# Will this change to a Trainium2 kernel pass its check?

The kernel runs 3 model parts in a row (loftr, citri, dsdec) on the 8 cores of one Trainium2 chip. It is written with Tile and Bass and kept as a source tree under src/, which a build step joins into one file. The check builds it, runs it in the instruction-level simulator with the race detector on, and compares the outputs with a reference. The source before the change passes.

## The change

~~~diff
--- a/src/dsdec/load.py
+++ b/src/dsdec/load.py
@@ -13,9 +13,9 @@
 def early(k):
     return by_heads(k, "w_uk") + whole(k, "w_kv", "dsdec_w_kv") + halves(k, "w_qd", "dsdec_w_q")
 def middle(k):
-    return by_heads(k, "w_uv") + halves(k, "w_gate", "dsdec_w_gate") + whole(k, "w_od", "dsdec_w_o")
+    return by_heads(k, "w_uv") + halves(k, "w_gate", "dsdec_w_gate")
 def late(k):
-    return halves(k, "w_upd", "dsdec_w_up")
+    return whole(k, "w_od", "dsdec_w_o") + halves(k, "w_upd", "dsdec_w_up")
 def last(k):
     down, at, out = k.ins["dsdec_w_down"][:, :].rearrange("(r x) n -> x r n", r=8), 0, []
     for m, size in enumerate(PIECES):
--- a/src/dsdec/run.py
+++ b/src/dsdec/run.py
@@ -3,7 +3,7 @@
 from src.common.names import ACT
 from src.common.sync import Section
 from src.dsdec import absorb, cache, context, ffn, fresh, merge, project, scores
-PIECES = range(12, 15)
+PIECES = range(10, 15)
 LATS = " ".join(f"lat{b}" for b in range(6))
 def turn_cache(k, name, numbers, engines=("act", "dve")):
     with Section(k, name, **cache.touched(numbers, engines)) as s:
@@ -16,14 +16,14 @@
         absorb.fill(k, s, *names)
 def query(k):
     with Section(k, "dsdec_query",
-                 pe="ones land_hsum parts w_sq mean16 squeezed w_ex sqT ident hT1 w_qd0 w_qd1 w_kv qn ukT qnT qr lat5 "
+                 pe="ones land_hsum parts w_sq mean16 squeezed w_ex sqT ident hT1 w_qd0 w_qd1 w_kv qn ukT qnT qr lat4 "
                     "b0 b1 b2 b3 b4 b5 b6 b7",
                  act="vecs2 squeezed gate xdT sqT qnT msg_q latT b1 b2 b5 b6",
                  dve="parts mean vecs2 mean16 gate gls y48 x48 xdT hT1 small qn kvs turns qc qs qr msg_q b0 b1 b3 b4 b7",
                  pool="small half") as s:
         last, gate = pool.run(k, s)
         s.early(last, "w_down0 w_down1 w_down2 w_down3")
-        cache.piece(k, s, 11, "act", bank=2)
+        cache.piece(k, s, 9, "act", bank=2)
         warm.spin(k, 3, bank=5)
         absorb.run(k, s, *project.run(k, s, finish.kept(k, s, gate)))
 def wait_for_queries(k):
--- a/src/loftr/norm_in.py
+++ b/src/loftr/norm_in.py
@@ -24,8 +24,8 @@
         affine = turn.affine_act if c > 1 else turn.affine_dve
         marks.append(affine(k, s, out[:, c, :], views[c // 2][:, c % 2, :], of(k, gain, c), of(k, bias, c)))
     return marks[1], marks[3]
-def run(k, s, *vectors):
-    a, b = normed(k, s, k["xa"][:, :], k["xb"][0:SIDE, :], k["xna"][:, :], k["xnb"][0:SIDE, :])
-    wait(k.nc.scalar, *vectors)
+def first(k, s, a, b, *vectors):
+    for engine in (k.nc.scalar, k.nc.vector):
+        wait(engine, *vectors)
     return turned(k, s, k["xna"], k["xnb"], k["hT"], "loftr_g_a", "loftr_b_a", (0, 1), a, b)
 
--- a/src/loftr/run.py
+++ b/src/loftr/run.py
@@ -4,6 +4,7 @@
 from src.common.sync import Section
 from src.dsdec import cache
 from src.loftr import attn_out, handover, keys, mix, mlp, norm_in, query, state
+from src.loftr.config import SIDE
 def front(k):
     with Section(k, "loftr_front",
                  pe="ones vec_rows tap_rows xna xnb hT ident pick bias w_k w_v ka kb vxa vxb b0 b1 b2 b3 b4 b5 b6 b7",
@@ -12,12 +13,14 @@
                  pool="stat_a stat_b half") as s:
         warm.prime(k, s, ACT.Exp)
         warm.spin(k, 8, bank=6)
+        normed = norm_in.normed(k, s, k["xa"][:, :], k["xb"][0:SIDE, :], k["xna"][:, :], k["xnb"][0:SIDE, :])
         early = vectors.turn(k, s, vectors.FIRST, "vec_rows", "vecs", 7)
-        warm.spin(k, 6, bank=6)
+        warm.spin(k, 5, bank=6)
+        keys.biases(k)
+        warm.spin(k, 7, bank=6)
+        ready = norm_in.first(k, s, *normed, early)
+        warm.spin(k, 2, bank=6)
         s.early(vectors.turn(k, s, vectors.TAPS, "tap_rows", "taps", 7, early), "taps")
-        keys.biases(k)
-        warm.spin(k, 4, bank=6)
-        ready = norm_in.run(k, s, early)
         warm.spin(k, 2, bank=6)
         keys.run(k, s, ready)
 def queries(k):
@@ -25,7 +28,7 @@
         query.run(k, s)
 def middle(k):
     with Section(k, "loftr_middle",
-                 pe="land_state ident sx qT mixa mixb mixT xa xb pick bias x2na x2nb h2T hidT xT_lo xT_hi un lat4 lat5 ones vec_rows2 "
+                 pe="land_state ident sx qT mixa mixb mixT xa xb pick bias x2na x2nb h2T hidT xT_lo xT_hi un lat3 lat4 ones vec_rows2 "
                     "b0 b1 b2 b3 b4 b5 b6 b7",
                  act="primed half sx mixT x2a x2b vecs h2T hidT xT_hi edges cstat un hTc vecs2 latT b0 b1 b2 b3 b4 b5 b6 b7",
                  dve="sx inv mixa mixb mixT stats statsb stat_a stat_b x2na x2nb vecs h2T x2a x2b ident taps diag_a xT_lo edges "
@@ -37,11 +40,10 @@
         def piece(*numbers, bank=None):
             for i in numbers:
                 pieces.append(cache.piece(k, s, i, "act", pieces[-1] if pieces else (), bank))
-        mixed = mix.run(k, s, state_in, lambda *read: (attn_out.start(k, *state_in, *read), piece(8), warm.spin(k, 2, bank=6)))
-        h2, x2 = attn_out.run(k, s, mixed, lambda: (warm.spin(k, 3, bank=6), piece(9), warm.spin(k, 3, bank=6)))
+        mixed = mix.run(k, s, state_in, lambda *read: (attn_out.start(k, *state_in, *read), piece(6), warm.spin(k, 2, bank=6)))
+        h2, x2 = attn_out.run(k, s, mixed, lambda: (warm.spin(k, 3, bank=6), piece(7), warm.spin(k, 3, bank=6)))
         hidden = mlp.up(k, s, h2)
-        taps.by_dve(k, s, 0)
-        diag = taps.by_dve(k, s, 1)
+        diag = taps.by_dve(k, s, 0)
         mlp.biases(k, x2)
         vectors.turn(k, s, vectors.SECOND, "vec_rows2", "vecs2", 3, hidden[3])
         y = {("a", 0): mlp.down(k, s, "a", 0, hidden), ("b", 0): mlp.down(k, s, "b", 0), ("a", 1): mlp.down(k, s, "a", 1)}
@@ -58,7 +60,7 @@
         last = conv.convolve(k, s, 3)
         s.early(last, "diag_b")
         warm.spin(k, 3, bank=4)
-        piece(10, bank=5)
+        piece(8, bank=5)
         warm.spin(k, 3, bank=4)
         conv.turned(k, s, *conv.normed(k, s, first, last))
         for mark in (turned, y["b", 1]):
--- a/src/schedule.py
+++ b/src/schedule.py
@@ -50,14 +50,15 @@
     loftr.front(k)
     taps.by_pool(k, 2)
     gather(k, 0, k["land_state"][:, :, :], k["part"][:, :])
-    taps.by_pool(k, 3)
+    for c in (3, 1):
+        taps.by_pool(k, c)
     k.stream.pause("land_state")
     up, down = loftr_load.weights(k, "w_mup", "w_mdown")
     lat = dsdec_load.cache(k)
     k.stream.run("stream_loftr2", [up, down, *lat[5:]])
     k.stream.run("stream_citri", citri_load.weights(k))
     loftr.queries(k)
-    dsdec.turn_cache(k, "cache_a", range(0, 8))
+    dsdec.turn_cache(k, "cache_a", range(0, 6))
     loftr.middle(k)
     rows_from_first(k, 2, k["x48"][:, :, :].rearrange("p c t -> p (c t)"), k["x48s"][:, :, :].rearrange("p c t -> p (c t)"))
     rows_to_first(k, 4, [(lambda r: k.rows0[r], k["y0a"][:, :]), (lambda r: k.tail0[r], k["y0b"][0:32, :])], [k.rows0, k.tail0])
@@ -68,8 +69,9 @@
     gather(k, 1, k["land_hsum"][:, :], k["msg_hsum"][:, :], "R p f -> S (R p) f")
     dsdec.fill(k, "hT1", "sqT", "msg_q", "q32", "p32")
     rows_from_first(k, 3, k["y48"][:, :, :].rearrange("p c t -> p (c t)"), k["y48s"][:, :, :].rearrange("p c t -> p (c t)"), last=True)
+    k.stream.run("stream_gate", dsdec_load.middle(k))
     k.stream.pause("y48")
-    k.stream.run("stream_middle", dsdec_load.middle(k) + dsdec_load.late(k))
+    k.stream.run("stream_up", dsdec_load.late(k))
 def last_layer(k):
     dsdec.turn_uk(k)
     dsdec.query(k)
~~~

## Review

Nothing has been read yet beyond the change itself. The change moves cache pieces, DMA streams, diag builds and the order inside loftr_front. What does the unchanged src/schedule.py order around the gathers, streams and Pool work?

~~~text
$ cat -n src/schedule.py | sed -n '1,80p'
1	from src.citri import load as citri_load
2	from src.citri import plan as citri_plan
3	from src.citri import run as citri
4	from src.citri import taps
5	from src.common import consts, vectors
6	from src.common.exchange import gather, open_links, rows_from_first, rows_to_first, scatter
7	from src.common.names import BF16
8	from src.common.stream import Stream
9	from src.dsdec import load as dsdec_load
10	from src.dsdec import plan as dsdec_plan
11	from src.dsdec import run as dsdec
12	from src.loftr import load as loftr_load
13	from src.loftr import plan as loftr_plan
14	from src.loftr import run as loftr
15	ORDER = ["load", "norm_in", "keys", "cache", "query", "taps", "state", "mix", "attn_out", "mlp", "handover", "conv", "uk", "uk_out",
16	         "up", "down", "pool", "kept", "project", "absorb", "own_gate", "fresh", "scores", "context", "citri_out", "y1_out", "mix_d", "merge",
17	         "ffn_up", "ffn_down", "end"]
18	def slots():
19	    return consts.slots() + vectors.slots() + loftr_plan.slots() + citri_plan.slots() + dsdec_plan.slots()
20	def loads(k):
21	    nc, table = k.nc, consts.tables(k.nc)
22	    consts.load_cast(k, table)
23	    k.stream.run("stream_first", loftr_load.weights(k, "w_k"))
24	    k.rank = nc.partition_id()
25	    own, side = loftr_load.rows(k)
26	    k.stream.group("rows_own", nc.sync, own)
27	    k.stream.group("rows_side", nc.sync, side)
28	    k.stream.group("vectors_early", nc.scalar, vectors.rows(k, "vec_rows", vectors.EARLY))
29	    k.stream.group("taps", nc.scalar, vectors.taps(k))
30	    k.stream.group("bias_early", nc.scalar, vectors.bias_rows(k, range(4)))
31	    k.stream.run("stream_loftr", loftr_load.weights(k, "w_v", "w_q", "w_o") + dsdec_load.cache(k)[0:5])
32	    k.stream.group("vectors_late", nc.sync, vectors.rows(k, "vec_rows2", vectors.LATE) + vectors.bias_rows(k, range(4, 8)))
33	    k.stream.group("tables", nc.sync, consts.rest(k, table) + dsdec_load.constants(k))
34	    loftr_load.fills(k)
35	def store(k, out, landing):
36	    k.nc.sync.dma_start(out=out, in_=landing, cond=k.rank < 1)
37	def run(k):
38	    with k.tc.manual_schedule():
39	        k.stream = Stream(k)
40	        k.rows0, k.tail0, k.rows1 = (k.nc.dram_tensor(name, [8, rows, cols], BF16)[:, :, :] for name, rows, cols in (
41	            ("y0_rows", 128, 512), ("y0_tail", 32, 512), ("y1_rows", 128, 1024)))
42	        landings = [k[n][:] for n in ("land_state", "land_hsum", "x48", "y48")] + [k.rows0, k.tail0]
43	        with open_links(k, landings, 5) as k.links:
44	            first_layers(k)
45	        landings = [k[n][:] for n in ("land_q", "land_k", "land_c", "land_m", "land_x", "land_h", "land_y")]
46	        with open_links(k, landings + [k.rows1], 8) as k.links:
47	            last_layer(k)
48	def first_layers(k):
49	    loads(k)
50	    loftr.front(k)
51	    taps.by_pool(k, 2)
52	    gather(k, 0, k["land_state"][:, :, :], k["part"][:, :])
53	    taps.by_pool(k, 3)
54	    k.stream.pause("land_state")
55	    up, down = loftr_load.weights(k, "w_mup", "w_mdown")
56	    lat = dsdec_load.cache(k)
57	    k.stream.run("stream_loftr2", [up, down, *lat[5:]])
58	    k.stream.run("stream_citri", citri_load.weights(k))
59	    loftr.queries(k)
60	    dsdec.turn_cache(k, "cache_a", range(0, 8))
61	    loftr.middle(k)
62	    rows_from_first(k, 2, k["x48"][:, :, :].rearrange("p c t -> p (c t)"), k["x48s"][:, :, :].rearrange("p c t -> p (c t)"))
63	    rows_to_first(k, 4, [(lambda r: k.rows0[r], k["y0a"][:, :]), (lambda r: k.tail0[r], k["y0b"][0:32, :])], [k.rows0, k.tail0])
64	    for odd in range(2):
65	        k.nc.scalar.dma_start(out=k["y0p"][64 * odd:64 * odd + 64, :], in_=k["y0a"][odd::2, :])
66	    k.stream.run("stream_query", citri_load.scale(k) + dsdec_load.early(k))
67	    citri.hidden(k)
68	    gather(k, 1, k["land_hsum"][:, :], k["msg_hsum"][:, :], "R p f -> S (R p) f")
69	    dsdec.fill(k, "hT1", "sqT", "msg_q", "q32", "p32")
70	    rows_from_first(k, 3, k["y48"][:, :, :].rearrange("p c t -> p (c t)"), k["y48s"][:, :, :].rearrange("p c t -> p (c t)"), last=True)
71	    k.stream.pause("y48")
72	    k.stream.run("stream_middle", dsdec_load.middle(k) + dsdec_load.late(k))
73	def last_layer(k):
74	    dsdec.turn_uk(k)
75	    dsdec.query(k)
76	    dsdec.fill(k, "xs", "mixTd", "hidTd")
77	    scatter(k, 0, k["land_q"][:, :, :], k["msg_q"][:, :, :])
78	    scatter(k, 1, k["land_k"][:, :, :], k["kvs"][:, :], "R (S j) f -> S j R f")
79	    dsdec.wait_for_queries(k)
80	    rows_to_first(k, 7, [(lambda r: k.rows1[r, 0::2, :], k["y1"][0:64, :]), (lambda r: k.rows1[r, 1::2, :], k["y1"][64:128, :])], [k.rows1])
~~~

The schedule shows streams, gathers and cache turning in program order. How does src/dsdec/cache.py number, place and touch the cache pieces?

~~~text
$ cat -n src/dsdec/cache.py | sed -n '1,47p'
1	from src.common import warm
2	from src.common.sync import wait
3	from src.dsdec.config import LATC, OWN_HEADS, PASTC, ROT, SEQS
4	BANK, SPIN = {"dve": 6, "act": 7}, 4
5	PIECES = [(b, c) for b in range(SEQS) for c in range(0, LATC, 2)] + [(b, LATC) for b in range(0, SEQS, 2)]
6	def piece(k, s, i, engine, last=(), bank=None):
7	    nc, (b, c) = k.nc, PIECES[i]
8	    rows = ROT if c == LATC else 128
9	    ps = k.bank16(bank or BANK[engine])[0:rows, :].rearrange("p (x s e) -> p x s e", x=2, s=PASTC)
10	    wait(nc.tensor, *last)
11	    for x in range(2):
12	        for n in range(PASTC):
13	            source = k["rot"][:, b + x, n, :] if c == LATC else k[f"lat{b}"][:, n, 128 * (c + x):128 * (c + x) + 128]
14	            m = nc.tensor.transpose(ps[:, x, n, :], source, k["ident"][:, :])
15	    m = s.pe(m)
16	    out = k["rotT"][:, b:b + 2, :] if c == LATC else k["latT"][:, b, c:c + 2, :]
17	    ps = ps.rearrange("p x s e -> p x (s e)")
18	    if engine == "act":
19	        wait(nc.scalar, m)
20	        return (s.act(nc.scalar.copy(out, ps)),)
21	    wait(nc.vector, m)
22	    return (s.dve(nc.vector.tensor_copy(out, ps)),)
23	def pieces(k, s, numbers, engines=("act", "dve")):
24	    last = dict.fromkeys(engines, ())
25	    for n, i in enumerate(numbers):
26	        engine = engines[n % len(engines)]
27	        last[engine] = piece(k, s, i, engine, last[engine])
28	        warm.spin(k, 2, bank=SPIN)
29	    return last
30	def touched(numbers, engines=("act", "dve")):
31	    out = {"pe": {"ident", "ones", f"b{SPIN}"}}
32	    for n, i in enumerate(numbers):
33	        (b, c), engine = PIECES[i], engines[n % len(engines)]
34	        out["pe"] |= {"rot" if c == LATC else f"lat{b}", f"b{BANK[engine]}"}
35	        out.setdefault(engine, set()).update({"rotT" if c == LATC else "latT", f"b{BANK[engine]}"})
36	    return {engine: " ".join(sorted(names)) for engine, names in out.items()}
37	def keys_up(k, s):
38	    nc, marks = k.nc, []
39	    for h in range(OWN_HEADS):
40	        ps = k.bank16(BANK["act"] - h)[:, 0:512]
41	        for c in range(LATC):
42	            m = nc.tensor.transpose(ps[:, 128 * c:128 * c + 128], k["w_uk"][:, c, h, :], k["ident"][:, :])
43	        marks.append(s.pe(m))
44	    wait(nc.scalar, marks[1])
45	    s.act(nc.scalar.copy(k["ukT"][:, 0, :], k.bank16(BANK["act"])[:, 0:512]))
46	    wait(nc.vector, marks[1])
47	    s.dve(nc.vector.tensor_copy(k["ukT"][:, 1, :], k.bank16(BANK["act"] - 1)[:, 0:512]))
~~~

The schedule shows streams run and paused around y48 and land_state. How does src/common/stream.py queue DMAs, count semaphores and pause?

~~~text
$ cat -n src/common/stream.py | sed -n '1,27p'
1	RING = 4
2	class Stream:
3	    def __init__(self, k):
4	        self.k, self.next = k, 0
5	        self.ring = [k.tc.alloc_semaphore(f"stream_{i}") for i in range(RING)]
6	    def run(self, name, loads):
7	        k, engine = self.k, self.k.nc.sync
8	        done, count = {}, {}
9	        with k.tc.tile_critical(name=name, done=done):
10	            for slot, out, source in loads:
11	                sem = self.ring[self.next % RING]
12	                self.next += 1
13	                if sem.name in count:
14	                    engine.wait_ge(sem, count[sem.name])
15	                engine.dma_start(out=out, in_=source).then_inc(sem, 16)
16	                count[sem.name] = count.get(sem.name, 0) + 16
17	                done.setdefault((sem, count[sem.name]), []).append(k[slot][:])
18	    def pause(self, landing):
19	        sync = self.k.nc.sync
20	        sync.keepalive_nop([sync.lower_ap(self.k[landing][:])])
21	    def group(self, name, engine, loads):
22	        k, done = self.k, {}
23	        sem = k.tc.alloc_semaphore(name)
24	        with k.tc.tile_critical(name=name, done=done):
25	            for _, out, source in loads:
26	                engine.dma_start(out=out, in_=source).then_inc(sem, 16)
27	            done[sem, 16 * len(loads)] = [k[slot][:] for slot in dict.fromkeys(load[0] for load in loads)]
~~~

The change reorders loftr_front and drops one tap build in loftr_middle. What is the full present order and set of marks in src/loftr/run.py?

~~~text
$ cat -n src/loftr/run.py | sed -n '1,65p'
1	from src.citri import conv, taps
2	from src.common import vectors, warm
3	from src.common.names import ACT
4	from src.common.sync import Section
5	from src.dsdec import cache
6	from src.loftr import attn_out, handover, keys, mix, mlp, norm_in, query, state
7	def front(k):
8	    with Section(k, "loftr_front",
9	                 pe="ones vec_rows tap_rows xna xnb hT ident pick bias w_k w_v ka kb vxa vxb b0 b1 b2 b3 b4 b5 b6 b7",
10	                 act="primed half hT vecs kma kea kmb keb vxa part b1 b4",
11	                 dve="xa xb stats statsb stat_a stat_b xna xnb vecs hT kma kmb kea keb ka kb vxb part b0 b2 b3 b5 b7",
12	                 pool="stat_a stat_b half") as s:
13	        warm.prime(k, s, ACT.Exp)
14	        warm.spin(k, 8, bank=6)
15	        early = vectors.turn(k, s, vectors.FIRST, "vec_rows", "vecs", 7)
16	        warm.spin(k, 6, bank=6)
17	        s.early(vectors.turn(k, s, vectors.TAPS, "tap_rows", "taps", 7, early), "taps")
18	        keys.biases(k)
19	        warm.spin(k, 4, bank=6)
20	        ready = norm_in.run(k, s, early)
21	        warm.spin(k, 2, bank=6)
22	        keys.run(k, s, ready)
23	def queries(k):
24	    with Section(k, "loftr_query", pe="hT w_q b2 b3", act="qm qe", dve="vecs b_q1 qm qe qT b2 b3") as s:
25	        query.run(k, s)
26	def middle(k):
27	    with Section(k, "loftr_middle",
28	                 pe="land_state ident sx qT mixa mixb mixT xa xb pick bias x2na x2nb h2T hidT xT_lo xT_hi un lat4 lat5 ones vec_rows2 "
29	                    "b0 b1 b2 b3 b4 b5 b6 b7",
30	                 act="primed half sx mixT x2a x2b vecs h2T hidT xT_hi edges cstat un hTc vecs2 latT b0 b1 b2 b3 b4 b5 b6 b7",
31	                 dve="sx inv mixa mixb mixT stats statsb stat_a stat_b x2na x2nb vecs h2T x2a x2b ident taps diag_a xT_lo edges "
32	                     "cstats cstat un hTc vecs2 b0 b1 b2 b3 b4 b5 b6 b7",
33	                 pool="stat_a stat_b cstat half xT_lo xT_hi x48s") as s:
34	        state_in = state.run(k, s)
35	        warm.prime(k, s, ACT.Gelu_apprx_tanh)
36	        pieces = []
37	        def piece(*numbers, bank=None):
38	            for i in numbers:
39	                pieces.append(cache.piece(k, s, i, "act", pieces[-1] if pieces else (), bank))
40	        mixed = mix.run(k, s, state_in, lambda *read: (attn_out.start(k, *state_in, *read), piece(8), warm.spin(k, 2, bank=6)))
41	        h2, x2 = attn_out.run(k, s, mixed, lambda: (warm.spin(k, 3, bank=6), piece(9), warm.spin(k, 3, bank=6)))
42	        hidden = mlp.up(k, s, h2)
43	        taps.by_dve(k, s, 0)
44	        diag = taps.by_dve(k, s, 1)
45	        mlp.biases(k, x2)
46	        vectors.turn(k, s, vectors.SECOND, "vec_rows2", "vecs2", 3, hidden[3])
47	        y = {("a", 0): mlp.down(k, s, "a", 0, hidden), ("b", 0): mlp.down(k, s, "b", 0), ("a", 1): mlp.down(k, s, "a", 1)}
48	        _, low = handover.run(k, s, 0, y["a", 0], y["b", 0])
49	        y["b", 1] = mlp.down(k, s, "b", 1)
50	        s.early(("pe", s.count["pe"]), "w_o w_mup w_mdown")
51	        conv.convolve(k, s, 0, low, diag)
52	        turned, high = handover.run(k, s, 1, y["a", 1], y["b", 1])
53	        for half, ready in enumerate((low, high)):
54	            handover.kept(k, s, half, ready)
55	        first = conv.convolve(k, s, 1)
56	        s.early(first, "diag_a")
57	        conv.convolve(k, s, 2, high)
58	        last = conv.convolve(k, s, 3)
59	        s.early(last, "diag_b")
60	        warm.spin(k, 3, bank=4)
61	        piece(10, bank=5)
62	        warm.spin(k, 3, bank=4)
63	        conv.turned(k, s, *conv.normed(k, s, first, last))
64	        for mark in (turned, y["b", 1]):
65	            s.early(mark, "y0a y0b")
~~~

The change moves one diag build from DVE to Pool. How does src/citri/taps.py build them and what guards each?

~~~text
$ cat -n src/citri/taps.py | sed -n '1,19p'
1	from src.citri.config import HALF, TAPS
2	from src.common.names import ALU
3	from src.common.sync import Section
4	def diag(k, c):
5	    return k["diag_a" if c < 2 else "diag_b"][:, c % 2]
6	def by_pool(k, c):
7	    with Section(k, f"citri_taps{c}", pool="ident taps " + ("diag_a" if c < 2 else "diag_b")) as s:
8	        shape = [128, TAPS, 128]
9	        for h in range(2):
10	            taps = k["taps"][:, :].rearrange("p (j h c) -> p j h c", j=TAPS, h=2)[:, :, h, c:c + 1]
11	            s.pool(k.nc.gpsimd.tensor_tensor(diag(k, c)[:, :, 128 * h:128 * h + 128],
12	                                             k["ident"][:, :].unsqueeze(1).to_broadcast(shape), taps.to_broadcast(shape), ALU.mult))
13	def by_dve(k, s, c):
14	    for j in range(TAPS):
15	        for h in range(2):
16	            tap = 8 * j + HALF * h + c
17	            m = k.nc.vector.tensor_scalar(diag(k, c)[:, j, 128 * h:128 * h + 128], k["ident"][:, :], k["taps"][:, tap:tap + 1],
18	                                          None, ALU.mult)
19	    return s.dve(m)
~~~

The change replaces norm_in.run by norm_in.first. What do normed, turned and the present run do in src/loftr/norm_in.py?

~~~text
$ cat -n src/loftr/norm_in.py | sed -n '1,30p'
1	from src.common import norms, turn
2	from src.common.sync import wait
3	from src.common.vectors import of
4	from src.loftr.config import EPS, ROWS, SIDE, TOKENS
5	def normed(k, s, xa, xb, outa, outb, ready_a=(), ready_b=()):
6	    root_a = norms.statistics(k, s, [xa], k["stats"], k["stat_a"][:, :], EPS, [ready_a])
7	    root_b = norms.statistics(k, s, [xb], k["statsb"][0:SIDE], k["stat_b"][0:SIDE, :], EPS, [ready_b])
8	    a = norms.centre(k, s, outa, xa, k["stat_a"], root_a)
9	    b = norms.centre(k, s, outb, xb, k["stat_b"][0:SIDE], root_b)
10	    return a, b
11	def turned(k, s, a, b, out, gain, bias, banks, ready_a, ready_b):
12	    nc, marks = k.nc, []
13	    views = [k.bank16(bank)[:, 0:2 * TOKENS].rearrange("p (c t) -> p c t", c=2) for bank in banks]
14	    wait(nc.tensor, ready_a)
15	    for c in range(4):
16	        nc.tensor.transpose(views[c // 2][:, c % 2, 0:ROWS], a[:, 128 * c:128 * c + 128], k["ident"][:, :])
17	    wait(nc.tensor, ready_b)
18	    for c in range(4):
19	        t = nc.tensor.transpose(views[c // 2][:, c % 2, ROWS:TOKENS], b[0:SIDE, 128 * c:128 * c + 128],
20	                                k["ident"][0:SIDE, 0:SIDE])
21	        if c % 2:
22	            wait(nc.scalar if c == 3 else nc.vector, s.pe(t))
23	    for c in range(4):
24	        affine = turn.affine_act if c > 1 else turn.affine_dve
25	        marks.append(affine(k, s, out[:, c, :], views[c // 2][:, c % 2, :], of(k, gain, c), of(k, bias, c)))
26	    return marks[1], marks[3]
27	def run(k, s, *vectors):
28	    a, b = normed(k, s, k["xa"][:, :], k["xb"][0:SIDE, :], k["xna"][:, :], k["xnb"][0:SIDE, :])
29	    wait(k.nc.scalar, *vectors)
30	    return turned(k, s, k["xna"], k["xnb"], k["hT"], "loftr_g_a", "loftr_b_a", (0, 1), a, b)
~~~

The change moves vectors.turn calls around the normalisation. What banks, engines and marks does src/common/vectors.py use?

~~~text
$ cat -n src/common/vectors.py | sed -n '1,53p'
1	from src.common.arena import Slot
2	from src.common.names import BF16, F32
3	from src.common.sync import wait
4	EARLY = {"loftr_g_a": 4, "loftr_b_a": 4, "loftr_b_q": 4, "loftr_g_m": 4, "loftr_b_m": 4, "loftr_b_mup": 8}
5	LATE = {"citri_g_a0": 8, "citri_b_a0": 8, "citri_b_up0": 16, "citri_b_down0": 8, "citri_b_sq0": 1, "citri_b_ex0": 8,
6	        "citri_ls0": 8, "dsdec_g_a": 16, "dsdec_g_m": 16, "spare": 1}
7	ROWS = EARLY | LATE
8	FIRST, SECOND = sum(EARLY.values()), sum(LATE.values())
9	TAPS = 11 * 8
10	BIAS = [("loftr_b_k", 0), ("loftr_b_v", 0), ("loftr_b_o", 0), ("loftr_b_mdown", 0), ("citri_b_down0", 0),
11	        ("citri_b_down0", 512), ("citri_b_ex0", 0), ("citri_b_ex0", 512)]
12	def slots():
13	    c = "const"
14	    return [
15	        Slot("vec_rows", (128, 128), BF16, c, 2816, "load", "keys"),
16	        Slot("vec_rows2", (128, 128), BF16, c, 256, "load", "mlp"),
17	        Slot("tap_rows", (128, 128), BF16, c, 3072, "load", "taps"),
18	        Slot("vecs", (128, FIRST), F32, c, 3328, "load", "end"),
19	        Slot("vecs2", (128, SECOND), F32, c, 3456, "load", "end"),
20	        Slot("taps", (128, TAPS), F32, c, 3840, "load", "mlp"),
21	        Slot("bias", (4, 512), BF16, c, 4256, "load", "mlp"),
22	        Slot("bias2", (4, 512), BF16, c, 1536, "load", "own_gate"),
23	    ]
24	def of(k, name, i=0, count=1):
25	    at = i
26	    for n, rows in ROWS.items():
27	        if n == name:
28	            break
29	        at += rows
30	    tile, at = ("vecs", at) if name in EARLY else ("vecs2", at - FIRST)
31	    return k[tile][:, at:at + count]
32	def add_bias(k, out, name, i=0, rows=128, cols=slice(0, 512)):
33	    r = BIAS.index((name, 512 * i))
34	    return k.nc.tensor.matmul(out, k["pick"][:, r % 4, 0:rows], k[table(r)][:, cols], start=True, stop=False)
35	def table(r):
36	    return "bias" if r < 4 else "bias2"
37	def rows(k, slot, names):
38	    out, at = [], 0
39	    for name in names:
40	        source = k.ins["citri_b_sq0" if name == "spare" else name][:].rearrange("(r c) -> r c", c=128)
41	        out.append((slot, k[slot][at:at + ROWS[name], :], source))
42	        at += ROWS[name]
43	    return out
44	def bias_rows(k, which):
45	    return [(table(r), k[table(r)][r % 4:r % 4 + 1, :], k.ins[BIAS[r][0]][BIAS[r][1]:BIAS[r][1] + 512].rearrange("(r c) -> r c", r=1))
46	            for r in which]
47	def taps(k):
48	    return [("tap_rows", k["tap_rows"][0:TAPS, :], k.ins["citri_taps0"][:, :].rearrange("j (c e) -> (j c) e", e=128))]
49	def turn(k, s, rows, source, out, bank, *ready):
50	    nc, turned = k.nc, k.bank16(bank)
51	    wait(nc.tensor, *ready)
52	    wait(nc.vector, s.pe(nc.tensor.transpose(turned[:, 0:rows], k[source][0:rows, :], k["ident"][0:rows, 0:rows])))
53	    return s.dve(nc.vector.tensor_copy(k[out][:, :], turned[:, 0:rows]))
~~~

The change moves w_od from dsdec_load.middle to dsdec_load.late, streamed after the y48 pause. Where does src/dsdec/plan.py place w_od and the other streamed tiles?

~~~text
$ cat -n src/dsdec/plan.py | sed -n '1,71p'
1	from src.common.arena import Slot
2	from src.common.names import BF16, F32
3	from src.dsdec.config import (CHUNKS, HID, KV, LATC, OWN_HEADS, PAD, PART, PARTS, PASTC, QUERY, ROWS, SEQS, SLICE, TOKENS)
4	def weights():
5	    half = CHUNKS // 2
6	    lat = [Slot(f"lat{b}", (128, PASTC, 512), BF16, "latn", 4096 * b, "load", "context") for b in range(SEQS)]
7	    pairs = [Slot(f"{n}{i}", (128, half, cols), BF16, region, at + 2 * half * cols * i, first, last)
8	             for n, cols, region, at, first, last in (("w_qd", OWN_HEADS * QUERY, "wa", 0, "up", "project"),
9	                                                      ("w_gate", HID, "diag", 0, "up", "ffn_up"),
10	                                                      ("w_upd", HID, "wa", 14592, "conv", "ffn_up")) for i in range(2)]
11	    return lat + pairs + [
12	        Slot("rot", (128, SEQS, PASTC, 64), BF16, "latn", 24576, "load", "cache"),
13	        Slot("latT", (128, SEQS, LATC, 512), BF16, "latt", 0, "cache", "scores"),
14	        Slot("rotT", (64, SEQS, 512), BF16, "latt", 24576, "cache", "scores"),
15	        Slot("w_kv", (128, CHUNKS, KV), BF16, "wa", 12288, "conv", "project"),
16	        Slot("w_uk", (128, LATC, OWN_HEADS, 128), BF16, "wa", 30720, "conv", "uk"),
17	        Slot("ukT", (128, OWN_HEADS, 512), BF16, "wa", 30720, "uk_out", "absorb"),
18	        Slot("w_od", (128, CHUNKS, SLICE), BF16, "cup", 11264, "down", "merge"),
19	        Slot("w_uv", (128, LATC, OWN_HEADS, 128), BF16, "wa", 25856, "conv", "mix_d"),
20	        Slot("w_downd", (128, 8, 3, SLICE), BF16, "cdown", 0, "kept", "ffn_down"),
21	        Slot("turns", (128, 2, 32), BF16, "const", 5280, "load", "end"),
22	        Slot("g_c", (SEQS, 512), BF16, "const", 5408, "load", "end"),
23	    ]
24	def slots():
25	    w, c, d = "work", "cup", "cdown"
26	    message = OWN_HEADS * PARTS * SEQS, OWN_HEADS * LATC * SEQS
27	    return weights() + [
28	        Slot("xdT", (128, CHUNKS // 2, TOKENS), BF16, w, 0, "kept", "own_gate"),
29	        Slot("sqT", (128, CHUNKS // 2, PAD), BF16, w, 1024, "kept", "project"),
30	        Slot("xsel", (128, 2, TOKENS), BF16, w, 768, "own_gate", "own_gate"),
31	        Slot("hT1", (128, CHUNKS, PAD), BF16, w, 2048, "kept", "project"),
32	        Slot("kvs", (TOKENS, KV), F32, w, 4096, "absorb", "absorb"),
33	        Slot("land_k", (SEQS, 8, KV), F32, c, 28672, "kept", "fresh"),
34	        Slot("qn", (128, 128), BF16, w, 4384, "absorb", "absorb"),
35	        Slot("qc", (128, 2, 32), F32, w, 4640, "absorb", "absorb"),
36	        Slot("qs", (128, 2, 32), F32, w, 4896, "absorb", "absorb"),
37	        Slot("qr", (128, 2, 32), BF16, w, 5152, "absorb", "absorb"),
38	        Slot("qnT", (128, 2, PAD), BF16, w, 7616, "absorb", "absorb"),
39	        Slot("msg_q", (128, 8, message[0]), BF16, w, 5504, "kept", "absorb"),
40	        Slot("land_q", (128, 8, message[0]), BF16, w, 6496, "kept", "scores"),
41	        Slot("q32", (128, PARTS, SEQS, 32), BF16, w, 25600, "kept", "scores"),
42	        Slot("p32", (128, PASTC, SEQS, 32), BF16, w, 27520, "kept", "context"),
43	        Slot("land_x", (128, 8, PART), BF16, c, 21504, "kept", "ffn_up"),
44	        Slot("land_h", (128, 8, 3 * PAD), BF16, c, 23552, "kept", "ffn_down"),
45	        Slot("land_y", (128, 8, PART), BF16, c, 26624, "kept", "end"),
46	        Slot("land_m", (128, 8, OWN_HEADS * PAD), BF16, c, 1024, "kept", "merge"),
47	        Slot("x2s", (128, PART), F32, d, 14336, "merge", "ffn_down"),
48	        Slot("x2s16", (128, PART), BF16, d, 14848, "merge", "merge"),
49	        Slot("xs", (128, PART), BF16, d, 15104, "own_gate", "merge"),
50	        Slot("h2Td", (128, CHUNKS, PAD), BF16, d, 15360, "ffn_up", "ffn_up"),
51	        Slot("gated", (128, HID), F32, d, 17408, "ffn_up", "ffn_up"),
52	        Slot("hidd", (PAD, HID), BF16, d, 18816, "ffn_up", "ffn_up"),
53	        Slot("hidTd", (128, 3, PAD), BF16, d, 19520, "kept", "ffn_up"),
54	        Slot("ys", (128, PART), BF16, d, 19904, "ffn_down", "end"),
55	        Slot("new", (SEQS, 512), BF16, d, 20160, "fresh", "context"),
56	        Slot("newT", (128, LATC, SEQS), BF16, d, 21184, "fresh", "scores"),
57	        Slot("rotn", (SEQS, 2, 32), BF16, d, 21248, "fresh", "fresh"),
58	        Slot("rotnT", (64, SEQS), BF16, d, 21376, "fresh", "scores"),
59	        Slot("kc", (SEQS, 2, 32), F32, d, 21408, "fresh", "fresh"),
60	        Slot("ks", (SEQS, 2, 32), F32, d, 21664, "fresh", "fresh"),
61	        Slot("junk", (128, 1024), BF16, d, 21920, "fresh", "ffn_up"),
62	        Slot("dots", (ROWS, SEQS), F32, d, 23968, "scores", "scores"),
63	        Slot("spread", (ROWS, SEQS), BF16, d, 24000, "scores", "context"),
64	        Slot("spreadT", (SEQS, ROWS), BF16, d, 24032, "context", "context"),
65	        Slot("p", (ROWS, 512), BF16, d, 24224, "scores", "context"),
66	        Slot("ctx", (ROWS, 512), BF16, d, 25248, "context", "context"),
67	        Slot("msg_c", (128, 8, message[1]), BF16, d, 26272, "context", "context"),
68	        Slot("land_c", (128, 8, message[1]), BF16, c, 0, "kept", "mix_d"),
69	        Slot("mixTd", (128, OWN_HEADS, PAD), BF16, d, 27808, "kept", "mix_d"),
70	        Slot("qd", (128, PARTS, ROWS), BF16, d, 28064, "scores", "scores"),
71	    ]
~~~

Those files give six hazards: lost order of diag_a writes, lat slots reordered across sections, bank 7 and vecs order in front, stream ring reuse, w_od in cup, w_uv and w_gate before the y48 pause. What does src/loftr/plan.py place in diag, cup and wa?

~~~text
$ cat -n src/loftr/plan.py | sed -n '1,49p'
1	from src.common.arena import Slot
2	from src.common.names import BF16, F32
3	from src.loftr.config import CHUNKS, HEADS, HIDDEN, LAND, TOKENS
4	def slots():
5	    w = "work"
6	    return [
7	        Slot("xa", (128, 512), BF16, w, 0, "load", "attn_out"),
8	        Slot("xb", (128, 512), BF16, w, 1024, "load", "attn_out"),
9	        Slot("xna", (128, 512), BF16, w, 2048, "norm_in", "norm_in"),
10	        Slot("xnb", (128, 512), BF16, w, 3072, "norm_in", "norm_in"),
11	        Slot("hT", (128, CHUNKS, TOKENS), BF16, w, 4096, "norm_in", "query"),
12	        Slot("qT", (128, CHUNKS, TOKENS), BF16, w, 5472, "query", "mix"),
13	        Slot("part", (128, LAND), BF16, w, 6848, "keys", "state"),
14	        Slot("land_state", (128, 8, LAND), BF16, w, 7392, "load", "state"),
15	        Slot("sx", (128, CHUNKS, 130), BF16, w, 11552, "load", "mix"),
16	        Slot("vxa", (128, HEADS, 65), BF16, w, 13600, "load", "keys"),
17	        Slot("vxb", (128, HEADS, 65), BF16, w, 14656, "load", "keys"),
18	        Slot("ka", (128, 512), BF16, w, 15712, "keys", "keys"),
19	        Slot("kb", (128, 512), BF16, w, 16736, "keys", "keys"),
20	        Slot("mixT", (128, CHUNKS, TOKENS), BF16, w, 17760, "mix", "attn_out"),
21	        Slot("x2a", (128, 512), F32, w, 19136, "attn_out", "mlp"),
22	        Slot("x2b", (128, 512), F32, w, 21184, "attn_out", "mlp"),
23	        Slot("kma", (128, 512), F32, w, 23232, "keys", "keys"),
24	        Slot("kea", (128, 512), BF16, w, 25280, "keys", "keys"),
25	        Slot("kmb", (128, 512), F32, w, 26304, "keys", "keys"),
26	        Slot("keb", (128, 512), BF16, w, 28352, "keys", "keys"),
27	        Slot("qm", (128, CHUNKS, TOKENS), F32, w, 23232, "query", "query"),
28	        Slot("qe", (128, CHUNKS, TOKENS), BF16, w, 25984, "query", "query"),
29	        Slot("mixa", (128, 512), BF16, w, 23232, "mix", "mix"),
30	        Slot("mixb", (128, 512), BF16, w, 24256, "mix", "mix"),
31	        Slot("inv", (128, 2, HEADS), F32, w, 25280, "mix", "mix"),
32	        Slot("b_q1", (128, 4), F32, w, 29376, "load", "query"),
33	        Slot("stats", (128, 12), F32, w, 29440, "norm_in", "mlp"),
34	        Slot("stat_a", (128, 2), F32, w, 29504, "norm_in", "mlp"),
35	        Slot("stat_b", (128, 2), F32, w, 29536, "norm_in", "mlp"),
36	        Slot("statsb", (128, 12), F32, w, 29568, "norm_in", "mlp"),
37	        Slot("x2na", (128, 512), BF16, w, 2048, "attn_out", "attn_out"),
38	        Slot("x2nb", (128, 512), BF16, w, 3072, "attn_out", "attn_out"),
39	        Slot("h2T", (128, CHUNKS, TOKENS), BF16, w, 4096, "attn_out", "mlp"),
40	        Slot("hidT", (128, HIDDEN, TOKENS), BF16, w, 5472, "mlp", "mlp"),
41	        Slot("y0a", (128, 512), BF16, w, 13600, "mlp", "down"),
42	        Slot("y0b", (128, 512), BF16, w, 14656, "mlp", "down"),
43	        Slot("w_q", (128, 4, 512), BF16, "wa", 0, "load", "query"),
44	        Slot("w_k", (128, 4, 512), BF16, "wa", 4096, "load", "keys"),
45	        Slot("w_v", (128, 4, 512), BF16, "wa", 8192, "load", "keys"),
46	        Slot("w_o", (128, 4, 512), BF16, "wa", 12288, "load", "attn_out"),
47	        Slot("w_mup", (128, 4, 1024), BF16, "wa", 16384, "load", "mlp"),
48	        Slot("w_mdown", (128, 8, 512), BF16, "wa", 24576, "load", "mlp"),
49	    ]
~~~

The loaded slots w_gate, w_od and w_uv lie in diag, cup and wa. Which citri tenants lie at the same bytes and until which phase in src/citri/plan.py?

~~~text
$ cat -n src/citri/plan.py | sed -n '1,41p'
1	from src.citri.config import CHUNKS, HALF, HIDDEN, KEPT, TAPS
2	from src.common.arena import Slot
3	from src.common.names import BF16, F32
4	def slots():
5	    w, c = "work", "const"
6	    halves = (128, HALF // 2, 138)
7	    out = [Slot(f"w_up{i}", (128, CHUNKS, 512), BF16, "cup", 8192 * i, "load", "up") for i in range(4)]
8	    out += [Slot(f"w_down{i}", (128, 4, 1024), BF16, "cdown", 8192 * i, "load", "pool") for i in range(4)]
9	    return out + [
10	        Slot("xT_lo", halves, BF16, w, 15712, "handover", "conv"),
11	        Slot("xT_hi", halves, BF16, w, 16288, "handover", "conv"),
12	        Slot("diag_a", (128, 2, TAPS, 256), BF16, "wa", 0, "taps", "conv"),
13	        Slot("diag_b", (128, 2, TAPS, 256), BF16, "diag", 0, "taps", "conv"),
14	        Slot("un", (128, CHUNKS, 128), BF16, w, 0, "conv", "conv"),
15	        Slot("cstats", (128, 12), F32, w, 23040, "conv", "conv"),
16	        Slot("cstat", (128, 3), F32, w, 23104, "conv", "conv"),
17	        Slot("hTc", (128, CHUNKS, 128), BF16, w, 2048, "conv", "up"),
18	        Slot("hidc", (128, HIDDEN, 128), BF16, w, 4096, "up", "down"),
19	        Slot("hsum", (128, HIDDEN), BF16, c, 2752, "up", "up"),
20	        Slot("hsum32", (128, HIDDEN), F32, c, 4192, "up", "up"),
21	        Slot("msg_hsum", (HIDDEN, 128), BF16, w, 24768, "up", "up"),
22	        Slot("land_hsum", (128, 128), BF16, c, 6432, "load", "pool"),
23	        Slot("parts", (128, 8, HIDDEN), BF16, w, 25024, "pool", "pool"),
24	        Slot("mean", (128, CHUNKS), F32, c, 2784, "pool", "pool"),
25	        Slot("yb", (128, 1024), BF16, w, 8192, "down", "citri_out"),
26	        Slot("y1", (128, 1024), BF16, w, 10240, "citri_out", "y1_out"),
27	        Slot("squeezed", (128, 128), BF16, w, 12288, "pool", "own_gate"),
28	        Slot("mean16", (128, CHUNKS), BF16, w, 12544, "pool", "pool"),
29	        Slot("y0p", (128, 512), BF16, w, 12576, "conv", "citri_out"),
30	        Slot("ls", (128, 1024), BF16, w, 16896, "down", "citri_out"),
31	        Slot("sig", (128, 1024), BF16, w, 18944, "own_gate", "citri_out"),
32	        Slot("yls", (128, 1024), BF16, w, 20992, "own_gate", "citri_out"),
33	        Slot("y48s", (128, CHUNKS, KEPT), BF16, w, 23552, "down", "down"),
34	        Slot("x48s", (128, HALF, KEPT), BF16, w, 24320, "handover", "conv"),
35	        Slot("x48", (128, HALF, KEPT), BF16, w, 29696, "load", "kept"),
36	        Slot("y48", (128, CHUNKS, KEPT), BF16, w, 30720, "load", "kept"),
37	        Slot("gate", (128, CHUNKS), F32, w, 24704, "pool", "kept"),
38	        Slot("gls", (128, CHUNKS), F32, w, 24736, "pool", "kept"),
39	        Slot("w_sq", (128, CHUNKS, 128), BF16, "gate", 0, "load", "pool"),
40	        Slot("w_ex", (128, 1024), BF16, "gate", 2048, "load", "own_gate"),
41	    ]
~~~

The semantics of tile_critical, done marks and semaphore reuse decide the ring hazard. Which docs lines describe them?

~~~text
$ grep -rnE 'tile_critical|done=|critical section|keepalive' docs
(library or docs, not printed)
~~~

w_q, w_k and w_v share wa bytes with diag_a. The docs grep pointed to 02-tile.md lines 118 to 170. What do they say on section entry waits, done values and shared semaphores?

~~~text
$ cat -n docs/trainium-docs/programming-models/02-tile.md | sed -n '116,172p'
(library or docs, not printed)
~~~

For sections with done=, 02-tile.md says that Tile holds a body instruction back until prior work on each tensor it uses is done, that accesses to tensors which alloc_sbuf_tensor_at placed on shared bytes under different names are kept in order in ordinary code and where a body begins or ends, and that an increment of a listed semaphore waits for the previous section's count. The timing and the mix and attn_out callbacks were not fully read. Does the changed kernel pass the check?

## Verdict

1. diag_a half 1 moves from DVE to Pool. 11 x 256 x 2 = 5632, so by_pool(1) writes wa 5632 to 11264; w_q ends at 4096, so its data stay intact. w_k and w_v are in loftr_front's pe list. 02-tile.md line 154 orders aliases at section edges, and line 153 makes convolve(1) on PE wait for Pool. convolve(0) still waits for by_dve(0).
2. loftr_front: the vecs turn is now awaited by ACT and DVE; the tap turn waits for early before PE rewrites bank 7. The transposes fill banks 0 and 1, spin 6. No wait on a later step of its own chain appears.
3. Cache: range(0, 6), then 6, 7, 8, 9, then 10 to 14 cover 15 pieces once. Pieces 6 and 7 read lat3, 8 and 9 lat4, 10 and 11 lat5; the pe lists match, and touched adds latT for ACT and DVE. Banks stay 7, 5 and 2; the pieces of dsdec_wait use 6 and 7.
4. Streams: a ring semaphore reused across the sections waits for the earlier count (line 157). w_gate follows diag_b and w_uv follows w_mdown, both released in loftr_middle; w_od stays behind the y48 pause.
5. The alias wait of loftr_query on Pool weighs most. In program order by_pool(1) stands behind gather 0, which needs no later query work, so the wait likely only delays.

Forecast: passes.

## The check

~~~text
tile_stack_loftr_citri_dsdec.py: 47 modules, 1690 lines
Relative error of output 0 in the simulator: 2.714e-03
Relative error of output 1 in the simulator: 3.326e-03
Relative error of output 2 in the simulator: 4.614e-03
1 passed
~~~

## What the pass rests on

The run passed, with relative errors 2.714e-03, 3.326e-03 and 4.614e-03. In loftr_front the copy into vecs now follows both centre steps on DVE, so their waits no longer stand between it and affine_dve. Does the race detector report vecs when norm_in.first drops the DVE wait and keeps the ACT wait?

The wait of nc.vector for early in norm_in.first orders the DVE copy that writes vecs before the affine_dve steps that read its gain and bias columns, on the same engine. In the old order, statistics and centre with their waits stood between these. Apart from the wait for early, DVE now waits there just for the PE mark of the transposes, and PE has waited for marks a and b, which precede the copy. Tile does not order the instructions of one body against each other, even on the same engine, so without this wait the read should be a data race.

~~~diff
--- a/src/loftr/norm_in.py
+++ b/src/loftr/norm_in.py
@@ -25,7 +25,7 @@
         marks.append(affine(k, s, out[:, c, :], views[c // 2][:, c % 2, :], of(k, gain, c), of(k, bias, c)))
     return marks[1], marks[3]
 def first(k, s, a, b, *vectors):
-    for engine in (k.nc.scalar, k.nc.vector):
+    for engine in (k.nc.scalar,):
         wait(engine, *vectors)
     return turned(k, s, k["xna"], k["xnb"], k["hT"], "loftr_g_a", "loftr_b_a", (0, 1), a, b)
 
~~~

Data race: the build likely succeeds and the simulator stops with RaceCondition on vecs, between the DVE tensor_copy in vectors.turn and an affine_dve read on DVE in loftr_front.

~~~text
tile_stack_loftr_citri_dsdec.py: 47 modules, 1690 lines
E   concourse.bass_interp.WorkerRaceCondition: Worker process crashed during simulation: 1 (exit code 1), 2 (exit code 1), 3 (exit code 1), 4 (exit code 1), 5 (exit code 1), 6 (exit code 1), 7 (exit code 1), 8 (exit code 1)
E   Worker 1 raised bass_rust.RaceCondition: Single-core race (core 0)
E   READ(timed_kernel/vecs_106) without proper synchronization with prior op WRITE(timed_kernel/vecs_106) which is DVE instruction #11, but this READ is only synchronized with DVE instructions through #10.
E   Prior Instruction I-390 : DVE TensorCopy wait:S[line_pe]>=1 out=[dt.float32@timed_kernel/vecs_106_set:[[28, 128], [1, 28]]] in=[dt.bfloat16@bank7_set:[[1024, 128], [1, 28]]]  update:S[line_dve]++1 layer=timed_kernel
E   Current Instruction I-420 : DVE TensorScalarPtr wait:S[line_pe]>=2 out=[dt.bfloat16@timed_kernel/hT_115_set:[[680, 128], [1, 170]]] in=[dt.bfloat16@bank0_set:[[1024, 128], [1, 170]], dt.float32@timed_kernel/vecs_106_set:[[28, 128], [1, 1]], dt.float32@timed_kernel/vecs_106_set+4:[[28, 128], [1, 1]]] op0=AluOpType.mult reverse0=False op1=AluOpType.add reverse1=False apply_transpose=False is_tensor_scalar_addr=False is_scalar_tensor_tensor=False is_tensor_tensor_scan=False negate_second_output=False  update:S[line_dve]++1 layer=timed_kernel
E   Prior WRITE AP: PhysicalAccessPattern(ap=[[28, 128], [1, 28]], offset=0, dtype=dt.float32, dynamic_ap_info=None, memref='timed_kernel/vecs_106', memsetref='timed_kernel/vecs_106_set', shape_register=None, bass_ap=None)
E   Current READ AP: PhysicalAccessPattern(ap=[[28, 128], [1, 1]], offset=0, dtype=dt.float32, dynamic_ap_info=None, memref='timed_kernel/vecs_106', memsetref='timed_kernel/vecs_106_set', shape_register=None, bass_ap=None)
E   Shadow view of prior WRITE:58
E   Shadow view of current READ:78
E   Prior Instruction Traceback:
E     File "test_sim_stack_loftr_citri_dsdec.py", line 1161, in test_tile_stack_loftr_citri_dsdec
E       _rtest()
E     File "test_sim_stack_loftr_citri_dsdec.py", line 867, in test_tile_stack_loftr_citri_dsdec
E       _ret = tile_stack_loftr_citri_dsdec_kernel(tc, ins, outs)
E     File "src/main.py:18, in tile_stack_loftr_citri_dsdec_kernel
E       schedule__run(common_kernel__Kernel(tc, ins, outs, schedule__slots(), schedule__ORDER))
E     File "src/schedule.py:44, in schedule__run
E       schedule__first_layers(k)
E     File "src/schedule.py:50, in schedule__first_layers
E       loftr_run__front(k)
E     File "src/loftr/run.py:17, in loftr_run__front
E       early = common_vectors__turn(k, s, common_vectors__FIRST, "vec_rows", "vecs", 7)
E     File "src/common/vectors.py:53, in common_vectors__turn
E       return s.dve(nc.vector.tensor_copy(k[out][:, :], turned[:, 0:rows]))
E   Current Instruction Traceback:
E     File "test_sim_stack_loftr_citri_dsdec.py", line 1161, in test_tile_stack_loftr_citri_dsdec
E       _rtest()
E     File "test_sim_stack_loftr_citri_dsdec.py", line 867, in test_tile_stack_loftr_citri_dsdec
E       _ret = tile_stack_loftr_citri_dsdec_kernel(tc, ins, outs)
E     File "src/main.py:18, in tile_stack_loftr_citri_dsdec_kernel
E       schedule__run(common_kernel__Kernel(tc, ins, outs, schedule__slots(), schedule__ORDER))
E     File "src/schedule.py:44, in schedule__run
E       schedule__first_layers(k)
E     File "src/schedule.py:50, in schedule__first_layers
E       loftr_run__front(k)
E     File "src/loftr/run.py:21, in loftr_run__front
E       ready = loftr_norm_in__first(k, s, *normed, early)
E     File "src/loftr/norm_in.py:30, in loftr_norm_in__first
E       return loftr_norm_in__turned(k, s, k["xna"], k["xnb"], k["hT"], "loftr_g_a", "loftr_b_a", (0, 1), a, b)
E     File "src/loftr/norm_in.py:25, in loftr_norm_in__turned
...
E     File "src/common/turn.py:3, in common_turn__affine_dve
E       return s.dve(k.nc.vector.tensor_scalar(out, x, gain, bias, common_names__ALU.mult, common_names__ALU.add))
E   caused by RuntimeError: in instruction I-420: OpDebugInfo(OpDebugInfoData { op_name: None, tensorizer_id: None, filename: Some("tile_stack_loftr_citri_dsdec.py"), lineno: Some(1180), bass_funcname: Some("common_turn__affine_dve"), kernel_name: Some("test_tile_stack_loftr_citri_dsdec:timed_kernel"), 
E   (The other workers' errors are in this exception's `raised`, and on stderr.)
1 failed
~~~

## Why

In loftr_front the change puts the DVE copy that fills vecs after the statistics and centre steps, so that no other DVE step stands between it and the affine_dve reads of vecs. In src/loftr/norm_in.py, first makes nc.vector, as well as nc.scalar, wait for early, the line_dve mark of that copy. With the DVE wait removed, the run stopped with RaceCondition: the copy was DVE instruction #11, and the read was synchronized with DVE instructions only through #10. The runs do not isolate the moved diag_a build, the cache pieces or the split stream. In these sources, the affine_dve reads of vecs in loftr_front held where statistics and centre with their waits stood between copy and read, or where DVE waited for the copy's mark, and failed where neither did.

Read before the verdict: src/schedule.py:1-80, src/dsdec/cache.py:1-47, src/common/stream.py:1-27, src/loftr/run.py:1-65, src/citri/taps.py:1-19, src/loftr/norm_in.py:1-30, src/common/vectors.py:1-53, src/dsdec/plan.py:1-71, src/loftr/plan.py:1-49, src/citri/plan.py:1-41, docs/trainium-docs/programming-models/02-tile.md:116-172.
